# Will this change to a Trainium2 kernel pass its check?

The kernel runs 3 model parts in a row (commandr, nemotron, minicpmd) on the 8 cores of one Trainium2 chip. It is written with Tile and Bass and kept as a source tree under src/, which a build step joins into one file. The check builds it, runs it in the instruction-level simulator with the race detector on, and compares the outputs with a reference. The source before the change passes.

## The change

~~~diff
--- a/src/commandr/schedule.py
+++ b/src/commandr/schedule.py
@@ -224,14 +224,14 @@
         self.fin.ex.close()
     def first_tiles_ours(self):
         self.first_blocks = self.down.first_tiles_ours(self.fin.got)
+    def last_tile_theirs(self, *ns):
+        for n in ns:
+            self.fin.ex.to_partner(n, self.down.last_tile_theirs(n))
     def last_tile(self):
         down, fin = self.down, self.fin
         fin.collect(range(2), self.first_blocks)
-        for n in (2, 3):
-            fin.ex.to_partner(n, down.last_tile_theirs(n))
         fin.collect([2], [down.finish(2, fin.got[2])])
-        for n in (4, 5):
-            fin.ex.to_partner(n, down.last_tile_theirs(n))
+        self.last_tile_theirs(4, 5)
         fin.collect([3], [down.finish(3, fin.got[3])])
         fin.collect([4, 5], [down.finish(n, fin.got[n]) for n in (4, 5)])
         fin.ex.own_sends_out()
--- a/src/nemotron/plan.py
+++ b/src/nemotron/plan.py
@@ -2,7 +2,7 @@
 from src.common.base import KB
 _KB = {
     "x": 48,
-    **{f"wq{b}": 64 + 4 * b for b in range(6)}, **{f"wk{b}": 67 + 4 * b for b in range(6)},
+    **{f"w{x}{b}": kb + at for b, kb in enumerate((72, 76, 64, 68, 80, 84)) for x, at in (("q", 0), ("k", 3))},
     "wv0": 0, "wv1": 3,
     "hT": 170, "wo0": 183.5, "wo1": 112, "wo2": 128,
     "rope_tab_f": 180, "rope_cs": 181.5, "ksin_f": 134, "xo": 26,
--- a/src/nemotron/schedule.py
+++ b/src/nemotron/schedule.py
@@ -27,13 +27,15 @@
             hand_over(self.ex, 0, x[:, :, :, i * n : (i + 1) * n], block, T, more=i < len(blocks) - 1)
         self.ex.close()
     def second_loads(self):
-        self.load("back", [x for b in (4, 5) for x in loads.keys_queries(self, b)] + loads.values(self) + loads.w_o(self))
+        self.load("back", [x for b in (4, 5) for x in loads.keys_queries(self, b)] + loads.values(self))
     def taken_over(self):
         self.ex.own_sends_out()
+        self.stream.open_gate()
     def w_up_loads(self):
-        w_up = loads.w_up(self)
-        w_up[9].gate = self.stream.new_gate()
-        self.load("w_up", w_up, depth=lambda n: 6)
+        w_o, w_up = loads.w_o(self), loads.w_up(self)
+        w_o[0].gate = self.stream.new_gate()
+        w_up[7].gate = self.stream.new_gate()
+        self.load("w_up", w_o + w_up, depth=lambda n: 6)
     def w_down_loads(self):
         w_down = [x for first, n in ((0, 1024), (1024, 1024), (2048, 512), (2560, 512)) for x in loads.w_down(self, first, n)]
         w_down[0].gate = self.stream.new_gate()
--- a/src/schedule.py
+++ b/src/schedule.py
@@ -10,11 +10,12 @@
     c.first_tiles_theirs()
     n.first_loads()
     c.first_tiles_ours()
+    c.last_tile_theirs(2, 3)
     n.take_over(c.first_blocks)
     n.second_loads()
     c.last_tile()
+    n.w_up_loads()
     n.taken_over()
-    n.w_up_loads()
     n.attention_half()
     n.ffn_half()
 
~~~

## Review

The diff moves the w_o loads and adds a gate on w_o[0] and a gate opening in src/nemotron/schedule.py, and shifts sends earlier in src/schedule.py. This look asks how that schedule file reads before the change, in particular which lines create gates, open them and load each stream.

~~~text
$ cat -n src/nemotron/schedule.py | sed -n '1,80p'
1	from src.common.base import F32, LN_EXP_TABLES, N_CORES, P
2	from src.common.exchange import Exchange
3	from src.common.handover import hand_over
4	from src.common.program import Layer
5	from src.common.warm import keep_warm
6	from src.nemotron import ffn_down, ffn_up, ln1, loads, tables, wo
7	from src.nemotron.attention import attention
8	from src.nemotron.config import BLOCK, D, NB, NM, NU, NX, PIECES, QH, T, TT
9	from src.nemotron.plan import PLACES, SMALL
10	from src.nemotron.qkv import norm_and_project
11	class Nemotron(Layer):
12	    def __init__(self, program, out):
13	        super().__init__(program, "nemotron", PLACES, SMALL, out)
14	        self.wk, self.wq, self.wv, self.wd = [], [], [], []
15	    def first_loads(self):
16	        self.load("front", loads.gain_rows(self) + [x for b in range(4) for x in loads.keys_queries(self, b)])
17	        tables.load_tables(self)
18	        tables.load_rank(self)
19	        tables.masks(self)
20	        tables.repeat_rope_rows(self)
21	    def take_over(self, blocks):
22	        senders, n = N_CORES, blocks[0].shape[2]
23	        self.x = self.tile("x", [TT, 2, senders * BLOCK])
24	        x = self.x[:].rearrange("t a (r f) -> t a r f", r=senders)
25	        self.ex = Exchange(self, [self.x[:]], stream="d", count_own=1)
26	        for i, block in enumerate(blocks):
27	            hand_over(self.ex, 0, x[:, :, :, i * n : (i + 1) * n], block, T, more=i < len(blocks) - 1)
28	        self.ex.close()
29	    def second_loads(self):
30	        self.load("back", [x for b in (4, 5) for x in loads.keys_queries(self, b)] + loads.values(self) + loads.w_o(self))
31	    def taken_over(self):
32	        self.ex.own_sends_out()
33	    def w_up_loads(self):
34	        w_up = loads.w_up(self)
35	        w_up[9].gate = self.stream.new_gate()
36	        self.load("w_up", w_up, depth=lambda n: 6)
37	    def w_down_loads(self):
38	        w_down = [x for first, n in ((0, 1024), (1024, 1024), (2048, 512), (2560, 512)) for x in loads.w_down(self, first, n)]
39	        w_down[0].gate = self.stream.new_gate()
40	        self.load("w_down", w_down)
41	    def attention_half(self):
42	        self.act.preload_act_table_set(LN_EXP_TABLES)
43	        tables.own_tokens(self)
44	        ln1.gain_columns(self)
45	        tables.rope_and_gain_tables(self, bank=4)
46	        self.mix_all = [self.tile(f"mix_all{g}", [P, N_CORES, T]) for g in range(QH)]
47	        self.x1_all = [self.tile(f"x1_all{m}", [P, N_CORES, NX]) for m in range(NM)]
48	        self.st_all = self.tile("st_all", [TT, N_CORES, 4], F32)
49	        self.st_own = self.tile("st_own", [TT, 4], F32)
50	        self.ex = Exchange(self, [t[:] for t in (*self.mix_all, *self.x1_all, self.st_all)])
51	        norm_and_project(self)
52	        attention(self, lambda g: wo.send_mix(self, g))
53	        self.w_down_loads()
54	        wo.residual(self)
55	        keep_warm(self, 8, self.bank(3, "warm")[:])
56	        for g in range(QH - 1):
57	            for m in range(NM):
58	                wo.project_head(self, g, m)
59	        self.xg = self.tile("xg", [P, NM, T])
60	        self.x1T = self.tile("x1T", [P, NM, T], F32)
61	        self.x1sq = self.tile("x1sq", [P, NM, T], F32)
62	        for m in range(NM):
63	            wo.project_head(self, QH - 1, m)
64	            wo.send_x1(self, m)
65	        wo.send_stats(self)
66	        keep_warm(self, 10, self.bank(7, "warm")[:])
67	        self.ex.close()
68	    def ffn_half(self):
69	        self.hid = self.tile("hid", [P, NU, T])
70	        ffn_up.start(self)
71	        wo.norm_tables(self)
72	        ffn_down.open_exchange(self)
73	        for i in range(len(self.up_bank)):
74	            ffn_up.finish(self, i)
75	            ffn_up.relu2(self, i)
76	        ffn_down.first_tiles(self)
77	        ffn_down.tiles(self, 0, range(len(ffn_down.DOWN_BANKS), 8))
78	        ffn_down.exchange_partials(self, 0)
79	        ffn_down.tiles(self, 1, range(8, 16))
80	        ffn_down.exchange_partials(self, 1)
~~~

In src/nemotron/schedule.py gates are created at lines 35 and 39; no open_gate is called there before the change, and taken_over (line 31) only awaits own sends. The changed code opens one there. This look asks where gates are made and opened over src/.

~~~text
$ grep -rnE 'gate|own_sends_out|second_loads|w_up_loads|taken_over|last_tile' src
src/nemotron/schedule.py:29:    def second_loads(self):
src/nemotron/schedule.py:31:    def taken_over(self):
src/nemotron/schedule.py:32:        self.ex.own_sends_out()
src/nemotron/schedule.py:33:    def w_up_loads(self):
src/nemotron/schedule.py:35:        w_up[9].gate = self.stream.new_gate()
src/nemotron/schedule.py:39:        w_down[0].gate = self.stream.new_gate()
src/nemotron/schedule.py:92:        self.ex.own_sends_out()
src/nemotron/attention.py:3:from src.common.softmax import exponentials, inverse, negated_max
src/nemotron/attention.py:61:            negated_max(self.k, self.nm[:, a : a + 1], self.s[0:TT, self.slots(a)])
src/nemotron/wo.py:8:    k.ex.gather(g, k.mixT[:, g, :], gate=g == QH - 1)
src/nemotron/wo.py:19:    k.ex.gather(QH + m, k.xg[:, m, :], into=k.x1_all[m][:, :, 0:T], gate=m == NM - 1)
src/schedule.py:14:    n.second_loads()
src/schedule.py:15:    c.last_tile()
src/schedule.py:16:    n.taken_over()
src/schedule.py:17:    n.w_up_loads()
src/commandr/down.py:103:    def last_tile(self, cols):
src/commandr/down.py:105:    def last_tile_theirs(self, n):
src/commandr/down.py:109:        pairs = self.last_tile(slice(first, first + width))
src/commandr/down.py:118:        pairs = self.last_tile(slice(NO + first, NO + first + width))
src/commandr/config.py:23:    spec = {name: (None, RANKS) for name in ("w_q", "w_k", "w_v", "w_gate", "w_up")}
src/commandr/schedule.py:148:        mlp.scale_gate(0)
src/commandr/schedule.py:198:        self.ex.own_sends_out()
src/commandr/schedule.py:220:        self.last_ex.own_sends_out()
src/commandr/schedule.py:227:    def last_tile(self):
src/commandr/schedule.py:231:            fin.ex.to_partner(n, down.last_tile_theirs(n))
src/commandr/schedule.py:234:            fin.ex.to_partner(n, down.last_tile_theirs(n))
src/commandr/schedule.py:237:        fin.ex.own_sends_out()
src/commandr/mlp.py:8:    def gate_bank(self, m):
src/commandr/mlp.py:14:            self.acc[kind, m] = self.k.bank(self.gate_bank(m) if kind == "g" else 7, kind)
src/commandr/mlp.py:21:    def scale_gate(self, m):
src/commandr/mlp.py:33:        gate = self.acc["g", m] = k.bank(self.gate_bank(m), "g")
src/commandr/mlp.py:52:            mult(g_s[:], gate[:, :T], rstd_bc[:])
src/commandr/mlp.py:53:            s.dve.frees(gate[:])
src/commandr/attention.py:4:from src.common.softmax import exponentials, inverse, negated_max
src/commandr/attention.py:26:        negated_max(self.k, self.top[:, i, heads[0] : heads[-1] + 1], s, SCALE)
src/commandr/loads.py:30:    src, loads = by_group(k.ins["w_gate" if kind == "g" else "w_up"]), []
src/commandr/pair.py:57:            self.gate = value
src/commandr/pair.py:86:                add(out, self.gate[:].rearrange("p j i t -> p j (i t)"), flat, n, ALU.mult)
src/commandr/pair.py:87:                s.dve.frees(value[:], self.gate[:], out)
src/common/sends.py:11:        self.own_sends_out()
(64 lines in all)
~~~

The list stopped at 40 of 64 lines before showing where gates are opened, though src/nemotron/wo.py:8 and 19 pass gate= to gather. self.stream.new_gate (src/nemotron/schedule.py:35) likely lives in src/common, so this look asks what src/common/stream.py says of gates, their counts and issue order.

~~~text
$ cat -n src/common/stream.py | sed -n '1,60p'
1	class Load:
2	    def __init__(self, tile, src, dst=None, gate=0):
3	        self.tile, self.src, self.dst, self.gate = tile, src, tile[:] if dst is None else dst, gate
4	class Stream:
5	    RING = 8
6	    def __init__(self, tc):
7	        self.tc, self.nc = tc, tc.nc
8	        self.ring = [tc.alloc_semaphore(f"stream{n}") for n in range(self.RING)]
9	        self.gate = tc.alloc_semaphore("stream_gate")
10	        self.issued = self.gates = self.opened = 0
11	    def issue(self, name, loads, depth=lambda n: Stream.RING):
12	        sp, first, counts, landed = self.nc.sync, self.issued, [0] * self.RING, []
13	        for n in range(len(loads)):
14	            slot = (first + n) % self.RING
15	            counts[slot] += 16
16	            landed.append((self.ring[slot], counts[slot]))
17	        done = {at: [load.tile[:]] for at, load in zip(landed, loads)}
18	        with self.tc.tile_critical(name=name, done=done):
19	            for n, load in enumerate(loads):
20	                if load.gate:
21	                    sp.wait_ge(self.gate, load.gate)
22	                for earlier in sorted({n - self.RING, n - min(depth(n), self.RING)}):
23	                    if earlier >= 0:
24	                        sp.wait_ge(*landed[earlier])
25	                sp.dma_start(out=load.dst, in_=load.src).then_inc(*((landed[n][0], 16)))
26	        self.issued += len(loads)
27	    def new_gate(self):
28	        self.gates += 1
29	        return self.gates
30	    def open_gate(self):
31	        self.opened += 1
32	        assert self.opened <= self.gates
33	        self.nc.gpsimd.nop().then_inc(self.gate, 1)
34	    def rows(self, engine, dst, src):
35	        return engine.dma_start(out=dst, in_=src)
~~~

src/common/stream.py:20-33 shows one gate semaphore, numbered gates, a wait on nc.sync before a gated load and the opening increment on nc.gpsimd. The diff also moves wq and wk blocks 0 to 3 within 64 to 80 KB. Which tensors, and which neighbours, stand in src/nemotron/plan.py?

~~~text
$ cat -n src/nemotron/plan.py | sed -n '1,50p'
1	from src.common.arena import SMALL_END
2	from src.common.base import KB
3	_KB = {
4	    "x": 48,
5	    **{f"wq{b}": 64 + 4 * b for b in range(6)}, **{f"wk{b}": 67 + 4 * b for b in range(6)},
6	    "wv0": 0, "wv1": 3,
7	    "hT": 170, "wo0": 183.5, "wo1": 112, "wo2": 128,
8	    "rope_tab_f": 180, "rope_cs": 181.5, "ksin_f": 134, "xo": 26,
9	    **{f"wu{i // 4}_{i % 4}": kb for i, kb in enumerate((88, 92.5, 97, 101.5, 106, 144, 148.5, 153, 157.5, 162, 8, 12.5))},
10	    "mix_all0": 17, "mix_all1": 20, "mix_all2": 23, "x1_all0": 166.5, "x1_all1": 140.75, "x1_all2": 124,
11	    "wd0_0": 118, "wd0_1": 134.75, "wd0_2": 189.5, "wd2_0": 64, "wd2_1": 70, "wd2_2": 76,
12	    "wd4_0": 36, "wd4_1": 39, "wd4_2": 195.5, "wd5_0": 82, "wd5_1": 85, "wd5_2": 0,
13	    "hid": 48, "rl_a0": 51.5, "rl_a1": 53, "part0": 54.5, "part1": 57.5, "part2": 60.5, "part3": 62,
14	    **{f"fin_all{n}": kb for n, kb in enumerate((112, 114, 116, 128, 130, 132))},
15	    "fin0": 3, "fin1": 3.5, "fin2": 4, "fin3": 4.25,
16	    "ga_rows": 33.5, "gm_rows": 34.5, "rope_raw": 34.75, "rope_rep": 35.25, "mixT": 33.5, "xg": 34.625,
17	    "x1T": 170, "x1sq": 172.25, "ln2_bc": 174.5, "ln2_d": 176, "rl_r0": 177.5, "rl_r1": 178.25,
18	}
19	_ATTENTION = 48 * KB
20	_OVER_X = {
21	    "ln_d": 0, "ln_e": 1536, "rk_t1": 0, "rk_t2": 768, "qcs0": 1536, "qcs1": 2304, "qcs2": 3072,
22	    "z_q0": 3840, "z_q1": 5568, "z_q2": 6720, "pe0": 3840, "pe1": 4416, "pe2": 4992,
23	    "pd0": 5568, "pd1": 5952, "pd2": 6336, "pT0": 6720, "pT1": 7296, "pT2": 7872, "vT": 8448,
24	    "ln_nmean": 8832, "ln_std": 9600, "ln_rstd": 10368, "z_k": 11136,
25	}
26	PLACES = {name: int(kb * KB) for name, kb in _KB.items()} | {name: _ATTENTION + at for name, at in _OVER_X.items()}
27	SMALL = (int(198.5 * KB), SMALL_END)
~~~

This look asks what src/commandr/plan.py places at 64 to 88 and at 112, 128 and 183.5 KB.

~~~text
$ grep -rnE . src/commandr/plan.py
1:from src.common.arena import SMALL_END
2:from src.common.base import KB
3:_SMALL = 198.5
4:_PLACES = {
5:    "hT0": 0, "hT1": 6, "hT2": 12, "hT3": 18,
6:    "x0": 24, "x1": 32, "x2": 40,
7:    "wkv0": 48, "wq0": 52, "wq0b": 56, "wkv1": 60, "wq1": 64, "wq1b": 68, "wkv2": 72, "wq2": 76, "wkv3": 84, "wq3": 88,
8:    "xc0": 144, "xc1": 152,
9:    "g_rows": 164, "xT": 166, "cs_raw": 170, "rows": 183.5,
10:    "mix_all0": 24, "mix_all1": 30, "mix_all2": 36, "mix_all3": 42,
11:    "gA0": 96, "gA1": 102, "gA2": 108, "gA3": 114, "uA0": 120, "uA1": 126, "uA2": 132, "uA3": 138,
12:    "gB0": 64, "gB1": 72, "uB0": 80, "uB1": 88, "gC0": 162, "gC1": 170, "uC0": 48, "uC1": 56,
13:    "S_h": 96, "T_g1": 120, "T_g2": 124, "T_g4": 128, "T_u1": 132, "T_u2": 183.5, "T_u4": 187.5,
14:    "power_f": 197, "pair_scratch": 178, "pair_g": 195.5, "pair_u": 192.5,
15:    "hid0": 144, "hid1": 147, "hid2": 150, "hid3": 153, "hid4": 156, "hid5": 159, "hid6": 136,
16:    "wo0": 64, "wo1": 72, "wo2": 80, "wo3": 88,
17:    "wd0": 120, "wd1": 162, "wd2": 8, "wd3": 16, "wd4": 96, "wd5": 104, "wd6": 88,
18:    "ra": 178, "rb": 180, "rot0": 182, "rot1": 195.5, "e1": 178, "pT": 183.5, "e0": 189.5,
19:    "g_s": 181, "s_s": 195.5, "u_s": 197, "own0": 182.5, "own56": 142, "own3": 142, "own4": 142.75,
20:    "kT": _SMALL, "own1": _SMALL,
21:    "S_mix1": 187.5, "S_mix2": 132, "S_mix3": 183.5, "T_mix1": 56, "T_mix2": 170, "T_mix3": 48,
22:    "S_hid0": 181, "S_hid1": 128, "S_hid2": 130, "S_hid3": 132, "S_hid4": 134, "S_hid5": 36, "S_hid6": 46,
23:    "T_hid0": 112, "T_hid1": 0, "T_hid2": 170, "T_hid3": 183.5, "T_hid4": 80, "T_hid5": 48, "T_hid6": 56,
24:    "common_sums": 142, "rest": 195.5, "x_mix": 193.5, "base": 24,
25:    "qT": 192.5, "mix": 192.5, "xres01": 178, "xres2": 191.5,
26:}
27:_PIECES = {
28:    "sent": (191.5, 192.5, 32, 32.28125, 32.5625, 32.8125),
29:    "got": (139, 140, 141, 141.28125, 141.5625, 141.8125),
30:    "fin": (None, None, 38, 40.25, 42.5, 44.5),
31:    "fin_own": (28, 29, 182.5, 182.78125, 183.0625, 183.3125),
32:}
33:PLACES = {name: int(kb * KB) for name, kb in _PLACES.items()} | {
34:    f"{name}{n}": int(kb * KB) for name, kbs in _PIECES.items() for n, kb in enumerate(kbs) if kb is not None}
35:SMALL = (int(_SMALL * KB) + 768, SMALL_END)
~~~

src/commandr/plan.py puts wo0 at 64, wo1 at 72, wo2 at 80, T_hid4 at 80, sent2 at 32 and own pieces 2 to 5 near 183; the sizes and releases were not shown. This look asks what last_tile_theirs at src/commandr/down.py:105 reads, writes and frees, now that pieces 2 and 3 come before take_over.

~~~text
$ cat -n src/commandr/down.py | sed -n '50,125p'
50	    def first_tiles_theirs(self, ready, behind):
51	        k, wino = self.k, self.wino
52	        wino.open_banks(PARTNER, ((2, 3), (6, 7)))
53	        self.common = k.tile("common_sums", [P, 3, HALF_N], F32)
54	        self.rest = k.tile("rest", [P, 2, 2, HALF_N], F32)
55	        sent = [k.tile(f"sent{g}", [P, 2, 2, HALF_N]) for g in PARTNER]
56	        sums_at = {}
57	        parts = [(h, at, i) for h in PLAIN for at in range(2) for i in range(2)]
58	        with k.section("theirs") as s:
59	            for m in range(ready, FC):
60	                self.sums(m, s.dve, groups=slice(0, 2))
61	                sums_at[m] = s.dve.n
62	            for m in range(ready, FC):
63	                self.sums(m, s.dve, which="T", groups=slice(2, 4))
64	                s.dve.frees(wino.t["hid", m][:])
65	            for m in range(FC):
66	                for g in PARTNER:
67	                    wait = lambda: s.dve.hold(k.pe, sums_at[m]) if m in sums_at and g == 0 else None
68	                    last = self.products(m, g, wait)
69	                for _ in range(behind[m]):
70	                    self.mix.add_plain(*parts.pop(0))
71	            s.pe.add(last)
72	            s.pe.frees(*self.operands(), *wino.used("hid", range(FC)), *(t[h][:] for t in (self.mix.all, k.wo) for h in PLAIN),
73	                       *(t for g in OWN for t in self.banks(g)))
74	            s.pe.hold(k.act)
75	            s.pe.hold(k.dve)
76	            for g in PARTNER:
77	                self.recombine(s, g, None, [[sent[g][:, i, j] for j in range(2)] for i in range(2)])
78	                s.dve.frees(sent[g][:], *self.banks(g))
79	            s.dve.frees(self.common[:], self.rest[:])
80	        return [t[:].rearrange("p i j n -> p i (j n)") for t in sent]
81	    def first_tiles_ours(self, got):
82	        k, wino, xres = self.k, self.wino, self.k.xres["xres01"]
83	        base = k.tile("base", [P, 2, 2, GROUP_N], F32)
84	        own = [k.tile(f"fin_own{n}", [P, 2, 2, HALF_N]) for n in range(2)]
85	        for n in range(len(OWN)):
86	            x = xres[:, :2, GROUP_N * n : GROUP_N * (n + 1)]
87	            k.dve.tensor_tensor(base[:, n], x, got[n][:], op=ALU.add)
88	        halves = lambda t, i: [t[:, i, j] for j in range(2)]
89	        with k.section("ours") as s:
90	            for g in OWN:
91	                for m in range(FC):
92	                    last = self.products(m, g)
93	                s.pe.add(last)
94	            s.pe.frees(*self.operands(), *wino.used("hid", range(FC)))
95	            for n, g in enumerate(OWN):
96	                s.pe.hold(k.act, n + 1)
97	                s.pe.hold(k.dve, n + 1)
98	                b = base[:, n].rearrange("p i (j n) -> p i j n", j=2)
99	                self.recombine(s, g, [halves(b, i) for i in range(2)], [halves(own[n], i) for i in range(2)])
100	                s.dve.frees(own[n][:], *self.banks(g))
101	            s.dve.frees(self.common[:], self.rest[:], base[:])
102	        return [t[:].rearrange("p i j n -> p i (j n)") for t in own]
103	    def last_tile(self, cols):
104	        return [(self.hid_all[m][:, r, token_tile(2)], self.k.wd[m][:, r, cols]) for m in range(FC) for r in range(DIE)]
105	    def last_tile_theirs(self, n):
106	        k, (_, first, width) = self.k, PIECES[n]
107	        acc = k.bank(LAST_BANKS[n][0], f"theirs{n}")
108	        sent, out = k.tile(f"sent{n}", [P, 1, width]), acc[:, :width]
109	        pairs = self.last_tile(slice(first, first + width))
110	        sum_and_store(k, f"their_piece{n}", [(pairs, out, lambda: k.dve.tensor_copy(sent[:, 0], out))], [acc],
111	                      self.operands(), [sent[:]])
112	        return sent[:]
113	    def finish(self, n, got):
114	        k, (_, first, width) = self.k, PIECES[n]
115	        rest = self.mix.x_mix[:, first : first + width]
116	        acc = k.bank(LAST_BANKS[n][1], f"piece{n}")
117	        own, out = k.tile(f"fin_own{n}", [P, 1, width]), acc[:, :width]
118	        pairs = self.last_tile(slice(NO + first, NO + first + width))
119	        sum_and_store(
120	            k, f"piece{n}", [(pairs, out, lambda: k.dve.tensor_tensor(own[:, 0], out, rest, op=ALU.add))], [acc],
121	            self.operands(), [own[:], self.mix.x_mix[:], got[:]],
122	            before=lambda: k.dve.tensor_tensor(rest, rest, got[:, 0], op=ALU.add))
123	        return own[:]
~~~

src/commandr/down.py:105-112 takes for piece n a bank by LAST_BANKS and a sent tile, and passes the operands to sum_and_store, whose body was not shown. The diff sends these through fin.ex.to_partner and opens a gate after own_sends_out. What does src/common/exchange.py order for arrivals and own_sends_out?

~~~text
$ cat -n src/common/exchange.py | sed -n '1,80p'
1	from contextlib import ExitStack
2	from src.common.base import ALL
3	from src.common.order import drop_wait
4	OWN_SEND_COUNTED = "the arrivals count this core's own send"
5	class Exchange:
6	    def __init__(self, k, dests, sems=None, stream=None, count_own=0):
7	        self.k, self.tc, self.dests = k, k.tc, list(dests)
8	        self.sems = list(sems) if sems else list(range(len(self.dests)))
9	        self.left = {s: [n for n, t in enumerate(self.sems) if t == s] for s in self.sems}
10	        self.total = dict.fromkeys(self.left, 0)
11	        self.stack = ExitStack()
12	        self.cc = self.stack.enter_context(self.tc.collective(
13	            replica_groups=ALL, shared_outs=self.dests, sems=len(self.left) + count_own, stream=stream))
14	        self.own, self.own_home = (self.cc.sems[-count_own], self.cc.sems[-1]) if count_own else (None, None)
15	        self.sources, self.own_total = [], 0
16	    def close(self):
17	        self.stack.close()
18	    def sem(self, n):
19	        return self.cc.sems[self.sems[n]]
20	    def arrive(self, n, increment, more=False):
21	        s = self.sems[n]
22	        self.total[s] += increment
23	        if more:
24	            return
25	        self.left[s].remove(n)
26	        if not self.left[s]:
27	            dests = [self.dests[j] for j, t in enumerate(self.sems) if t == s]
28	            self.cc.wait_inc(self.sem(n), self.total[s], acquire=dests)
29	    def gather(self, n, mine, pattern="R p f -> S p R f", **how):
30	        return self._broadcast(n, mine, repeat=pattern, **how)
31	    def scatter(self, n, mine, pattern, **how):
32	        return self._broadcast(n, mine, rearrange=pattern, **how)
33	    def _broadcast(self, n, mine, into=None, counted=False, gate=False, more=False, sizes=None, **pattern):
34	        into = self.dests[n] if into is None else into
35	        own = {"local_sem": self.own} if counted else {}
36	        inc = self.cc.remote_dma_broadcast_einops(into, mine, remote_sem=self.sem(n), sizes=sizes, **pattern, **own)
37	        send = self.cc.last_trigger
38	        if counted:
39	            self.sent([mine], self.k.nc.gpsimd.remote_dma_broadcast_local_sem_inc)
40	        if gate:
41	            self.k.stream.open_gate()
42	        self.arrive(n, inc, more)
43	        return send
44	    def sent(self, sources, increment):
45	        self.sources += sources
46	        self.own_total += increment
47	    def own_sends_out(self):
48	        if self.own_total:
49	            self.cc.wait_inc(self.own, self.own_total, acquire_for_writing=self.sources, block_collective=True)
50	        self.sources, self.own_total = [], 0
51	    def reads_arrivals(self, readers, send):
52	        drop_wait(self.k, readers, send, OWN_SEND_COUNTED)
~~~

src/common/exchange.py:28 makes the destination's acquire on arrival, and 47-50 waits out own sends with block_collective. Open: order of fin.ex sends, ring reuse in src/common/stream.py, bytes of wo0 to wo2, gate order. In which order do collect and to_partner stand in src/commandr/schedule.py?

~~~text
$ cat -n src/commandr/schedule.py | sed -n '184,240p'
184	        pair.act_sums()
185	        self.ex.to_die([HEADS + 3], [self.hidden(3)])
186	        pair.weight_sums("g")
187	        self.ex.to_die([HEADS + 4], [self.hidden(4)])
188	        loads.residual(self, self.act, [2])
189	        self.load("w_o", [x for h in HEAD_LIST for x in loads.w_o(self, h)])
190	        loads.own_columns(self, self.sp)
191	        pair.weight_sums("u")
192	        pair.half("g")
193	        self.load("w_down01", loads.w_down(self, 0) + loads.w_down(self, 1))
194	        self.mix.open()
195	        self.mix.sums(2, "T")
196	        own = self.tile("own56", [P, 2, T])
197	        pair.half("u", own[:])
198	        self.ex.own_sends_out()
199	        self.load("w_down2", loads.w_down(self, 2))
200	        self.last_ex.to_die([0, 1], [own[:, 0], own[:, 1]], behind=[self.wd[2]])
201	        self.last_ex.close()
202	    def mix_output(self):
203	        mix, down = self.mix, self.down
204	        self.load("w_down345", [x for m in (3, 4, 5) for x in loads.w_down(self, m)])
205	        for h in HEAD_LIST:
206	            mix.add_to_last(h)
207	        mix.sums(2, "S")
208	        mix.sums(1)
209	        mix.sums(3)
210	        mix.keep()
211	        down.sums(0)
212	        mix.add(2)
213	        mix.add(1)
214	        down.sums(1)
215	        mix.add(3)
216	        self.load("w_down6", loads.w_down(self, 6))
217	        loads.residual(self, self.sp, [0, 1])
218	        down.sums(2)
219	    def first_tiles_theirs(self):
220	        self.last_ex.own_sends_out()
221	        self.fin = Collect(self, stream="c")
222	        for n, sent in enumerate(self.down.first_tiles_theirs(ready=3, behind=(1, 1, 1, 1, 0, 0, 0))):
223	            self.fin.ex.to_partner(n, sent)
224	        self.fin.ex.close()
225	    def first_tiles_ours(self):
226	        self.first_blocks = self.down.first_tiles_ours(self.fin.got)
227	    def last_tile(self):
228	        down, fin = self.down, self.fin
229	        fin.collect(range(2), self.first_blocks)
230	        for n in (2, 3):
231	            fin.ex.to_partner(n, down.last_tile_theirs(n))
232	        fin.collect([2], [down.finish(2, fin.got[2])])
233	        for n in (4, 5):
234	            fin.ex.to_partner(n, down.last_tile_theirs(n))
235	        fin.collect([3], [down.finish(3, fin.got[3])])
236	        fin.collect([4, 5], [down.finish(n, fin.got[n]) for n in (4, 5)])
237	        fin.ex.own_sends_out()
~~~

src/commandr/schedule.py:227-237 gives program order: pieces 2 to 5 sent on fin.ex, then own sends awaited at 237; to_partner and collect bodies were not shown. The loads and their waits stand in a tile_critical section with done= (src/common/stream.py:18). What do docs say of tile_critical?

~~~text
$ grep -rnE 'tile_critical|block_collective|critical section|wait_inc' docs
(library or docs, not printed)
~~~

The grep pointed to docs/trainium-docs/programming-models/02-tile.md, lines 118 to 140 and 324. What do lines 118 to 175 of that page say for sections with done= and their semaphores?

~~~text
$ cat -n docs/trainium-docs/programming-models/02-tile.md | sed -n '116,176p'
(library or docs, not printed)
~~~

Open: whether work before the gate's nop needs nc.sync behind the gated section. Which lines of src/ issue work on nc.sync, and which touch the gate, LAST_BANKS or Collect?

~~~text
$ grep -rnE '\bsp\b|nc\.sync|open_gate|LAST_BANKS =|class Collect|def (to_partner|collect|hand_over)' src
src/main.py:20:    nc.sync.dma_start(out=mine[:, :], in_=y[:rows, :cols])
src/main.py:23:    nc.sync.dma_start(out=x[:, :], in_=every[0:rows, :])
src/nemotron/ffn_down.py:61:        k.sp.dma_start(out=dst[:, 0:P], in_=own)
src/nemotron/ffn_down.py:63:        k.sp.dma_start(out=dst[:, P:], in_=k.fin_all[n][:, 1:, :].rearrange("t r c -> t (r c)"))
src/commandr/down.py:5:LAST_BANKS = {2: (2, 3), 3: (6, 7), 4: (0, 1), 5: (2, 4)}
src/commandr/schedule.py:190:        loads.own_columns(self, self.sp)
src/commandr/schedule.py:217:        loads.residual(self, self.sp, [0, 1])
src/commandr/collect.py:4:class Collect:
src/commandr/collect.py:17:    def collect(self, ns, blocks):
src/commandr/collect.py:31:                self.k.sp.dma_start(out=dst[i if tiles == 2 else 2][:, 0, :], in_=own[:, i, :])
src/commandr/collect.py:34:                self.k.sp.dma_start(out=dst[i][:, 1:, :], in_=self.landing[n][1:, :, i, :].rearrange("c t n -> t c n"))
src/commandr/collect.py:36:            self.k.sp.dma_start(out=dst[2][:, 1:, :], in_=self.landing[n][:, 1:, :])
src/commandr/loads.py:47:    half, _ = own_columns(k, k.sp)
src/common/sends.py:32:    def to_partner(self, n, mine):
src/common/handover.py:5:def hand_over(exchange, n, x, mine, tokens, more=False):
src/common/stream.py:12:        sp, first, counts, landed = self.nc.sync, self.issued, [0] * self.RING, []
src/common/stream.py:21:                    sp.wait_ge(self.gate, load.gate)
src/common/stream.py:24:                        sp.wait_ge(*landed[earlier])
src/common/stream.py:25:                sp.dma_start(out=load.dst, in_=load.src).then_inc(*((landed[n][0], 16)))
src/common/stream.py:30:    def open_gate(self):
src/common/exchange.py:41:            self.k.stream.open_gate()
src/common/program.py:17:        self.pe, self.dve, self.act, self.pool, self.sp = nc.tensor, nc.vector, nc.scalar, nc.gpsimd, nc.sync
src/minicpmd/common.py:48:        self.pe, self.dve, self.act, self.pool, self.sp = nc.tensor, nc.vector, nc.scalar, nc.gpsimd, nc.sync
src/minicpmd/stream.py:27:                        k.sp.wait_ge(*landed(earlier))
src/minicpmd/stream.py:28:                k.sp.dma_start(out=dst, in_=src).then_inc(k.ring[n % ring], 16)
src/minicpmd/ffn.py:88:    k.sp.dma_start(out=k.outs[0][:, :], in_=y_all[:].rearrange("b r f -> b (r f)"))
src/minicpmd/kernel.py:12:    k.sp.keepalive_nop([k.sp.lower_ap(t[:]) for t in tiles])
~~~

The list shows output copies on nc.sync at src/commandr/collect.py:31-36, the LAST_BANKS at src/commandr/down.py:5, and openings through src/common/exchange.py:41. Still open is whether GpSimd's path to the new nop waits for these copies. What does src/commandr/collect.py send, wait for and copy out?

~~~text
$ cat -n src/commandr/collect.py | sed -n '1,45p'
1	from src.common.base import DIE, N_CORES, P
2	from src.common.sends import Sends
3	from src.commandr.config import NO, PIECES
4	class Collect:
5	    def __init__(self, k, stream):
6	        self.k = k
7	        self.got = [k.tile(f"got{n}", [P, tiles, width]) for n, (tiles, _, width) in enumerate(PIECES)]
8	        self.landing = [
9	            k.nc.dram_tensor(f"{k.name}_landing{n}", [N_CORES, P, tiles, width], self.got[n].dtype) if tiles == 2 else
10	            k.tile(f"fin{n}", [P, N_CORES, width]) for n, (tiles, _, width) in enumerate(PIECES)]
11	        whole = [t[:, :, :, :] if tiles == 2 else t[:] for t, (tiles, _, _) in zip(self.landing, PIECES)]
12	        got = [t[:] for t in self.got]
13	        sems = [0, 1, 2, 3, 4, 4, *range(5, 5 + len(whole))]
14	        self.ex = Sends(k, got + whole, sems=sems, stream=stream, count_own=2)
15	    def block_of(self, rank):
16	        return 2 * (rank % DIE) + rank // DIE
17	    def collect(self, ns, blocks):
18	        first = len(self.got)
19	        def place_of(n, r):
20	            block = self.block_of(r)
21	            if PIECES[n - first][0] == 2:
22	                return self.landing[n - first][block]
23	            return self.landing[n - first][:, block : block + 1, :]
24	        self.ex.to_home([first + n for n in ns], blocks, place_of, lambda n, own=None: self.store(n - first, own),
25	                        ns[-1] == len(PIECES) - 1)
26	    def store(self, n, own=None):
27	        tiles, c0, width = PIECES[n]
28	        dst = self.k.out[:, :].rearrange("(i t) (c n) -> i t c n", t=P, n=NO)[:, :, :, c0 : c0 + width]
29	        if own is not None:
30	            for i in range(tiles):
31	                self.k.sp.dma_start(out=dst[i if tiles == 2 else 2][:, 0, :], in_=own[:, i, :])
32	        elif tiles == 2:
33	            for i in range(tiles):
34	                self.k.sp.dma_start(out=dst[i][:, 1:, :], in_=self.landing[n][1:, :, i, :].rearrange("c t n -> t c n"))
35	        else:
36	            self.k.sp.dma_start(out=dst[2][:, 1:, :], in_=self.landing[n][:, 1:, :])
~~~

src/commandr/collect.py:13-14 gives pieces 2 and 3 their own arrival semaphores, and 26-36 copies out on nc.sync; those lines did not show whether GpSimd waits for the copies. Gate counts close on lines that were read; the sizes of the moved tiles, the nc.sync order and the bodies of to_partner and hand_over stay open. Which result does the check give?

## Verdict

1. The change moves the w_o loads into the gated w_up section, adds a gate opening in taken_over, sends pieces 2 and 3 before take_over and permutes the blocks at 64 to 80 KB.
2. Places: blocks 0 to 3 keep the same four 4 KB slots (src/nemotron/plan.py:5 and the diff). Piece 2 starts at 32 KB and piece 4 at 32.5625 KB (src/commandr/plan.py:28); x starts at 48. The w_o places were already loaded before last_tile; the loads now come after it.
3. Gates: w_o[0] takes 1, w_up[7] 2, w_down[0] 3. Openings come from taken_over, src/nemotron/wo.py:8 and wo.py:19. One engine increments (src/common/stream.py:33), and the assertion at line 32 holds. The w_o loads stand behind gate 1, so project_head does not wait for gate 2.
4. Ring: stream.py:22-24 waits before slot reuse within a section; by line 157 of 02-tile.md, for a semaphore listed in done=, Tile adds its count at the section's entry to the body's own wait_ge, and an increment is held back until the count of the section before is complete.
5. Sends: pieces 2 and 3 have separate semaphores (src/commandr/collect.py:13); banks 2 and 6 (src/commandr/down.py:5) are ordinary tiles.
6. Weightiest risk, open: nc.sync blocks on gate 1 while output copies (collect.py:31-36) stand behind it and GpSimd needs them before the nop. The copies are traced earlier and likely issue earlier, so a deadlock is unlikely. The bodies of to_partner and hand_over were not read. The kernel likely passes.

Forecast: passes.

## The check

~~~text
tile_stack_commandr_nemotron_minicpmd.py: 50 modules, 2886 lines
Relative error of output 0 in the simulator: 5.560e-03
Relative error of output 1 in the simulator: 8.346e-03
Relative error of output 2 in the simulator: 8.626e-03
1 passed
~~~

## What the pass rests on

The check passed with all three outputs within tolerance; it did not show whether GpSimd waits for the copies at src/commandr/collect.py:31-36. The gate count in src/common/stream.py:20-33 now takes three values, opened in taken_over and at src/nemotron/wo.py:8 and 19. Does the kernel stop if the new opening alone is taken away?

The opening in taken_over supplies one of three increments of stream_gate. The gates are 1 on w_o[0], 2 on w_up[7] and 3 on w_down[0]; the other openings come from src/nemotron/wo.py:8 and 19. Without it each gate waits for the opening that follows its own: w_o for the last mix send, w_up[7] for the last x1 send. Gate 3 then needs a third increment that does not come, so nc.sync stays at the wait of src/common/stream.py:21 ahead of w_down[0], and the readers of w_down wait for ever.

~~~diff
--- a/src/nemotron/schedule.py
+++ b/src/nemotron/schedule.py
@@ -30,7 +30,6 @@
         self.load("back", [x for b in (4, 5) for x in loads.keys_queries(self, b)] + loads.values(self))
     def taken_over(self):
         self.ex.own_sends_out()
-        self.stream.open_gate()
     def w_up_loads(self):
         w_o, w_up = loads.w_o(self), loads.w_up(self)
         w_o[0].gate = self.stream.new_gate()
~~~

A deadlock of the run is likely: nc.sync waits for stream_gate to reach 3 while its count stays at 2, and engines that read the w_down tiles wait for its loads.

~~~text
tile_stack_commandr_nemotron_minicpmd.py: 50 modules, 2885 lines
E   concourse.bass_interp.DeadlockException: Deadlock detected!
Core 7 deadlocked waiting for Sem109 (stream_gate), sem=2 is_ge 3 in I-16588
Core 7 deadlocked waiting for Sem105 (stream4), sem=176 is_ge 192 in I-28417
Core 7 deadlocked waiting for Sem139 (PE_88), sem=1197 is_ge 1246 in I-17127
Core 7 deadlocked waiting for Sem139 (PE_88), sem=1197 is_ge 1267 in I-17384
Core 7 deadlocked waiting for Sem138 (DVE_88), sem=326 is_ge 332 in I-76575
(cores stuck: [0, 1, 2, 3, 4, 5, 6, 7]; every core's waits and its program are in check.log)
1 failed
~~~

## Why

The change adds a gate on w_o[0] in w_up_loads of src/nemotron/schedule.py, so the waits on stream_gate become 1 for w_o[0], 2 for w_up[7] and 3 for w_down[0]. The new open_gate in taken_over adds one increment to the two of src/nemotron/wo.py:8 and 19. With that call removed, the run deadlocked: on core 7 stream_gate stood at 2 against a wait for 3, and all eight cores were stuck. The runs do not isolate the permuted wq and wk places, the earlier sends of pieces 2 and 3, or the order of the output copies of src/commandr/collect.py against the gated loads. Here the versions with as many openings of stream_gate as numbered gates passed, and the one with three gates and two openings deadlocked.

Read before the verdict: src/nemotron/schedule.py:1-80, src/common/stream.py:1-60, src/nemotron/plan.py:1-50, src/commandr/down.py:50-125, src/common/exchange.py:1-80, src/commandr/schedule.py:184-240, docs/trainium-docs/programming-models/02-tile.md:116-176, src/commandr/collect.py:1-45.
